# Will this change to a Trainium2 kernel pass its check?

The kernel runs 3 model parts in a row (pe, gru, lumina) on the 8 cores of one Trainium2 chip. It is written with Tile and Bass and kept as a source tree under src/, which a build step joins into one file. The check builds it, runs it in the instruction-level simulator with the race detector on, and compares the outputs with a reference. The source before the change passes.

## The change

~~~diff
--- a/src/common/results.py
+++ b/src/common/results.py
@@ -1,5 +1,4 @@
 from src.common.names import BF, CORES
-RUN = 4096
 class Rows:
     def __init__(self, k, name, rows, width):
         self.name, self.pieces = name, []
@@ -16,10 +15,9 @@
             k.x.arrived(line, key)
         line.e.clobber_nop([line.e.lower_ap(self.buf[:, :, :])])
         line.e.nop().then_inc(self.got, 1)
-    def store(self, k, out, blocks, first):
-        n = CORES * 16
-        dst = out[first * n : (first + blocks) * n, :].rearrange("(i c b) d -> i c (b d)", c=CORES, b=16)
-        src = self.buf[:, 16 * first : 16 * (first + blocks), :].rearrange("c (i b) d -> i c (b d)", b=16)
-        for i in range(blocks):
-            k.nc.sync.dma_start(out=dst[i], in_=src[i], cond=k.pid < 1, max_dma_last_dim=RUN)
+    def store(self, k, out, blocks):
+        dst = out[:, :].rearrange("(i c b) d -> i c (b d)", c=CORES, b=16)
+        src = self.buf[:, :, :].rearrange("c (i b) d -> i c (b d)", b=16)
+        for i in range(0, blocks, 2):
+            k.nc.sync.dma_start(out=dst[i : i + 2], in_=src[i : i + 2], cond=k.pid < 1)
 
--- a/src/schedule.py
+++ b/src/schedule.py
@@ -40,11 +40,11 @@
         k.x.arrived(k.sp, "h2b")
         warm(k, banks.of("warm_wo2"), 12)
         tables.use(k, tables.SILU)
-    y0.store(k, k.outs[0], 10, 0)
-    y1.store(k, k.outs[1], 6, 0)
+    y0.store(k, k.outs[0], 10)
+    y1.store(k, k.outs[1], 6)
     with passage(k, "tail", plan.TAIL_USE, (y2,)):
         mlp_of_lumina.run(k, x2, lambda cols, ready: y2.send(k, 0, 32, sb.l_yn[:, cols], ready, cols=cols))
         k.x.departed(k.pool, k.x.sent)
         y2.arrived(k, k.sp)
-    y2.store(k, k.outs[2], 2, 0)
+    y2.store(k, k.outs[2], 2)
 
~~~

## Review

The diff rewrites the method store in src/common/results.py: pairs of blocks per transfer, no max_dma_last_dim. This read opens that whole file to learn what memory buf is and what stands in arrived before store reads it.

~~~text
$ cat -n src/common/results.py | sed -n '1,40p'
1	from src.common.names import BF, CORES
2	RUN = 4096
3	class Rows:
4	    def __init__(self, k, name, rows, width):
5	        self.name, self.pieces = name, []
6	        self.buf = k.nc.dram_tensor(f"rows_{name}", [CORES, rows, width], BF)
7	        self.got = k.tc.alloc_semaphore(f"got_{name}")
8	    def send(self, k, at, n, src, *ready, cols=slice(None)):
9	        key = f"{self.name}_{at}_{cols.start or 0}"
10	        for line, mark in ready:
11	            k.pool.after(line, mark)
12	        k.x.send(key, self.buf[:, at : at + n, cols], src, repeat="R p f -> S R p f")
13	        self.pieces.append(key)
14	    def arrived(self, k, line):
15	        for key in self.pieces:
16	            k.x.arrived(line, key)
17	        line.e.clobber_nop([line.e.lower_ap(self.buf[:, :, :])])
18	        line.e.nop().then_inc(self.got, 1)
19	    def store(self, k, out, blocks, first):
20	        n = CORES * 16
21	        dst = out[first * n : (first + blocks) * n, :].rearrange("(i c b) d -> i c (b d)", c=CORES, b=16)
22	        src = self.buf[:, 16 * first : 16 * (first + blocks), :].rearrange("c (i b) d -> i c (b d)", b=16)
23	        for i in range(blocks):
24	            k.nc.sync.dma_start(out=dst[i], in_=src[i], cond=k.pid < 1, max_dma_last_dim=RUN)
~~~

Lines 3-24 show buf is a DRAM tensor, that arrived ends with a clobber_nop on it and an increment of got, and that store holds no wait of its own. The third hunk lies in src/schedule.py: in what order do send, arrived and store stand there for y0, y1 and y2, and with what row counts?

~~~text
$ cat -n src/schedule.py | sed -n '1,52p'
1	from concourse import mybir
2	from src.common import banks, tables
3	from src.common.results import Rows
4	from src.common.sections import passage, trunk
5	from src.common.warm import warm
6	from src.gru import layer as gru
7	from src.lumina import enter, plan
8	from src.lumina import layer as lumina
9	from src.lumina import mlp as mlp_of_lumina
10	from src.pe import layer as pe
11	from src.pe import mlp
12	def run(k):
13	    with k.tc.manual_schedule(engines={mybir.EngineType.SP}):
14	        stages(k)
15	def stages(k):
16	    sb = k.sb
17	    y0, y1, y2 = Rows(k, "y0", 160, 1024), Rows(k, "y1", 96, 768), Rows(k, "y2", 32, 1536)
18	    with trunk(k, "trunk"):
19	        y, entry = pe.run(k)
20	        angles = lumina.Angles(k)
21	        g, late, early = gru.run(k, entry, [lambda: None, lambda: lumina.prefetch_late(k)])
22	        x = enter.norm_and_send(k, g, late)
23	    with passage(k, "project", plan.PROJECT_USE, (), (y0, y1)):
24	        ones = enter.blank(k)
25	        wide, narrow = mlp.rows(k, y)
26	        k.pe.after(k.dve, narrow)
27	        angles.make(k)
28	        k.x.arrived(k.pool, enter.NALL[1])
29	        y0.send(k, 0, 128, sb.pe_y0n[:, 0], (k.act, wide))
30	        y0.send(k, 128, 32, sb.pe_y0n[0:32, 1], (k.dve, narrow))
31	        turns, v = lumina.project_heads(k, angles.mark, ones)
32	        y1.send(k, 64, 32, sb.g_y1[0:32, 1], (k.act, late[1]))
33	        y1.send(k, 0, 64, sb.g_y1[0:64, 0], (k.act, early()[1]))
34	    with passage(k, "heads", plan.HEADS_USE):
35	        lumina.weigh_heads(k, turns, v)
36	    with passage(k, "middle", plan.MIDDLE_USE, (y0, y1)):
37	        x2 = lumina.middle(k, x)
38	        for out in (y0, y1):
39	            out.arrived(k, k.sp)
40	        k.x.arrived(k.sp, "h2b")
41	        warm(k, banks.of("warm_wo2"), 12)
42	        tables.use(k, tables.SILU)
43	    y0.store(k, k.outs[0], 10, 0)
44	    y1.store(k, k.outs[1], 6, 0)
45	    with passage(k, "tail", plan.TAIL_USE, (y2,)):
46	        mlp_of_lumina.run(k, x2, lambda cols, ready: y2.send(k, 0, 32, sb.l_yn[:, cols], ready, cols=cols))
47	        k.x.departed(k.pool, k.x.sent)
48	        y2.arrived(k, k.sp)
49	    y2.store(k, k.outs[2], 2, 0)
~~~

src/schedule.py lines 29-49 send y0 160 rows, y1 96, y2 32, run arrived inside passages given (y0, y1) and (y2,), and store after those passages close; 10, 6 and 2 blocks of 16 equal those rows. Line 4 imports passage from src/common/sections.py: what does it do with its results and with got?

~~~text
$ cat -n src/common/sections.py | sed -n '1,50p'
1	from contextlib import contextmanager
2	def trunk(k, name):
3	    return k.tc.tile_critical(name=name)
4	@contextmanager
5	def passage(k, name, uses, rows=(), sends=()):
6	    fin = k.tc.alloc_semaphore(f"fin_{name}")
7	    lines = (k.pe, k.act, k.dve, k.pool)
8	    done = {(fin, len(lines)): [*k.sb.whole(uses), *(r.buf[:, :, :] for r in sends)]}
9	    done |= {(r.got, 1): [r.buf[:, :, :]] for r in rows}
10	    with k.tc.tile_critical(name=name, done=done):
11	        yield
12	        for line in lines:
13	            line.after(line, line.n)
14	            line.e.nop().then_inc(fin, 1)
~~~

src/schedule.py lines 43-49 place the stores outside any passage, so their wait must come from elsewhere. Which lines over the whole of src/ name the semaphore got, the dma_start calls, max_dma_last_dim, the method store, or the constant RUN?

~~~text
$ grep -rnE '\.got\b|dma_start|max_dma_last_dim|\.store\(|\bRUN\b|nc\.sync' src
src/main.py:17:        self.pool, self.sp = Line(tc, nc.gpsimd, "pool"), Line(tc, nc.sync, "sp")
src/pe/load.py:6:        batches[t].load(k.nc.sync, k.sb.pe_x[:, t], k.ins["pe_x"][t * 128 : (t + 1) * 128, :])
src/pe/load.py:9:        batch.load(k.nc.sync, k.sb.pe_angn[:, i], k.ins[name][:, :].rearrange("(t p) d -> p t d", p=128))
src/pe/load.py:14:    batch.load(nc.sync, sb.pe_xo[:, 0], mine[0:1, 0:8].squeeze(0))
src/pe/load.py:15:    batch.load(nc.sync, sb.pe_xo[0:32, 1], mine[0:1, 8:10].squeeze(0))
src/schedule.py:43:    y0.store(k, k.outs[0], 10, 0)
src/schedule.py:44:    y1.store(k, k.outs[1], 6, 0)
src/schedule.py:49:    y2.store(k, k.outs[2], 2, 0)
src/common/sections.py:9:    done |= {(r.got, 1): [r.buf[:, :, :]] for r in rows}
src/common/lines.py:23:        engine.dma_start(out=out, in_=in_).then_inc(self.sem, 16)
src/common/stream.py:14:        self.sp.e.dma_start(out=out, in_=in_).then_inc(self.sems[lane], 16)
src/common/results.py:2:RUN = 4096
src/common/results.py:7:        self.got = k.tc.alloc_semaphore(f"got_{name}")
src/common/results.py:18:        line.e.nop().then_inc(self.got, 1)
src/common/results.py:24:            k.nc.sync.dma_start(out=dst[i], in_=src[i], cond=k.pid < 1, max_dma_last_dim=RUN)
src/common/vectors.py:42:    ins, engine = k.ins, k.nc.sync
~~~

src/common/sections.py line 9 maps got at 1 to the whole buf, so Tile is told when buf is complete; src/ sets max_dma_last_dim in results.py line 24 alone. Where does lib/concourse define that argument and its default?

~~~text
$ grep -rnE 'max_dma_last_dim|MAX_DMA|max_desc|num_descriptors|DMA_.*(MAX|LIMIT)' lib/concourse
(library or docs, not printed)
~~~

The search pointed to lib/concourse/bass_core_rust.pyi line 749, where the argument of that name of balance_dma_aps defaults to the constant MAX_DMA_LAST_DIM, and to line 536 for its type without a value. How is a DMA's last dimension split there, and which shapes are refused?

~~~text
$ cat -n lib/concourse/bass_core_rust.pyi | sed -n '715,775p'
(library or docs, not printed)
~~~

Those lines give the signature of balance_dma_aps and no splitting rule, so the shape question stays open. results.py lines 12-16 lean on k.x.send and k.x.arrived, and grep listed src/common files without the exchange; which semaphores and counts stand behind an arrival before store reads buf?

~~~text
$ cat -n src/common/exchange.py | sed -n '1,50p'
1	class Exchange:
2	    def __init__(self, tc, nc):
3	        self.tc, self.nc = tc, nc
4	        self.left, self.sent = tc.alloc_semaphore("exchange_left"), 0
5	        self.came = {}
6	    def send(self, key, dst, src, behind=None, **pattern):
7	        if behind:
8	            self.arrived(*behind)
9	        sem = self.tc.alloc_semaphore(f"came_{key}")
10	        self.nc.gpsimd.remote_dma_broadcast_einops(dst, src, sem, self.left, **pattern)
11	        self.sent += self.nc.gpsimd.remote_dma_broadcast_local_sem_inc
12	        self.came[key] = (sem, 16)
13	        return self.sent
14	    def gather(self, key, dst, src, behind=None):
15	        return self.send(key, dst, src, behind, repeat="R p f -> S p R f")
16	    def scatter(self, key, dst, src, behind=None):
17	        return self.send(key, dst, src, behind, rearrange="R p S f -> S p R f")
18	    def arrived(self, line, key):
19	        sem, value = self.came[key]
20	        if line.seen.get(key, 0) < value:
21	            line.e.wait_ge(sem, value)
22	            line.seen[key] = value
23	    def departed(self, line, sent):
24	        if line.seen.get("left", 0) < sent:
25	            line.e.wait_ge(self.left, sent)
26	            line.seen["left"] = sent
~~~

exchange.py lines 9-22 give each key its own semaphore with arrival value 16, waited on the line passed in, so the store's arrival guard is outside the diff. Still open is the default DMA run limit: which docs lines speak of the last dimension, descriptor size or a 64 KiB limit?

~~~text
$ grep -rnE 'MAX_DMA_LAST_DIM|last dim|last_dim|64 ?Ki?B|65536|65535|descriptor.*(limit|most|max|size|long)|balance|cond=' docs
(library or docs, not printed)
~~~

The docs search pointed to docs/trainium-docs/engines/05-dma-engines.md lines 154-163 (engines per DMA and the cap on descriptors) and 197 (skipped DMAs with cond), besides docs/SKILL.md line 58. How are 2 by 8 rows treated?

~~~text
$ cat -n docs/trainium-docs/engines/05-dma-engines.md | sed -n '148,202p'
(library or docs, not printed)
~~~

Pairs likely use fewer engines, and the cap on descriptors likely lies far off. The slice of out is gone, so its full row count now decides the split: which lines of src/ define outs, their shapes and pid?

~~~text
$ grep -rnE 'outs\b|\bpid\b|ExternalOutput' src
src/main.py:12:    def __init__(self, tc, ins, outs):
src/main.py:13:        self.tc, self.nc, self.ins, self.outs = tc, tc.nc, ins, outs
src/main.py:14:        self.pid = tc.nc.partition_id()
src/main.py:33:def tile_stack_pe_gru_lumina_kernel(tc, ins, outs):
src/main.py:34:    k = Kern(tc, ins, outs)
src/pe/project.py:65:    outs = [(slice(0, 64), dst[0:64, 0, cols]), (slice(64, 128), dst[0:64, 1, cols])]
src/pe/project.py:69:        (k.dve, before.sin if before else None), sb.pe_t1[:, which, 0:n], sb.pe_t2[:, which, 0:n], outs,
src/pe/load.py:13:    mine = x[bass.ds(k.pid, 1)]
src/schedule.py:43:    y0.store(k, k.outs[0], 10, 0)
src/schedule.py:44:    y1.store(k, k.outs[1], 6, 0)
src/schedule.py:49:    y2.store(k, k.outs[2], 2, 0)
src/common/results.py:24:            k.nc.sync.dma_start(out=dst[i], in_=src[i], cond=k.pid < 1, max_dma_last_dim=RUN)
src/common/rope.py:27:def rotate(k, raw, raw_mark, n, cos, sin, bank, bank_free, t1, t2, outs):
src/common/rope.py:37:    for rows, dst in outs:
~~~

Src/ passes outs in from outside and gives no shapes, so 1280, 768 and 256 rows are likely, inferred from old slices that had to fill each output. The earlier docs search also pointed to lines 522-532 of 05-dma-engines.md: do they show a value for the default run limit?

~~~text
$ cat -n docs/trainium-docs/engines/05-dma-engines.md | sed -n '505,550p'
(library or docs, not printed)
~~~

A value for the default run limit was not shown. Last open matter: how does Tile match a later access to the done regions of tile_critical, by overlap or by exact pattern?

~~~text
$ grep -rnE '\bdone\b.*(region|overlap|semaphore|AP|access|wait|critical)|tile_critical.*done' docs/SKILL.md
(nothing)
~~~

The search of docs/SKILL.md printed nothing, so those lines did not show how Tile matches the done regions; that and the value of the default run limit stay open. The reads otherwise gave unchanged sends, semaphores and store positions.

## Verdict

1. The change moves two blocks per transfer instead of one and drops the 4096 run limit. The calls in src/schedule.py lines 43, 44 and 49 keep their places.
2. Addresses: the old calls passed first = 0, so the whole-tensor patterns name the same elements, provided each output has 128 rows per block. That is likely, since the passing stores had to fill it. Blocks 10, 6 and 2 are even, so no block is missed or repeated; this closes the count.
3. Read before arrival: exchange.py lines 9-22 give each key its own semaphore with a wait at 16; results.py lines 15-18 wait for each piece on SP, then touch buf whole and raise got. sections.py line 9 maps got at 1 to the whole buf. The diff changes none of it. How Tile matches a pair of blocks to that region was not read; overlap is likely, so this stays slightly open.
4. Refusal by shape: a row is 16*1024*2 = 32768 bytes for y0 and 16*1536*2 = 49152 for y2. The source has three dimensions with a contiguous last one. For nc.sync transfers on trn2 the DMA page sets a cap of 65,535 descriptors on each engine, the semaphore's own included; that is likely far away. The default limit itself was not seen, so this risk weighs most; it likely comes out harmless.
5. Fewer engines per transfer likely cost time, not correctness.

Forecast: passes.

## The check

~~~text
tile_stack_pe_gru_lumina.py: 46 modules, 1836 lines
Relative error of output 0 in the simulator: 2.944e-03
Relative error of output 1 in the simulator: 3.911e-03
Relative error of output 2 in the simulator: 4.373e-03
1 passed
~~~

## What the pass rests on

The check passed with relative errors 2.944e-03, 3.911e-03 and 4.373e-03, so the default run limit and the pairing did no harm. Safety likely rests most on the arrival wait in results.py line 15 ahead of clobber_nop and got. Does the check fail when that wait alone goes?

The call k.x.arrived(line, key) in Rows.arrived makes SP wait until each piece's semaphore came reaches 16 before SP touches buf whole and raises got. The paired stores read the rows of two blocks from all 8 sender slots of buf, and got is the mark of its completeness declared to Tile. Without the wait, got can rise while remote writes are still under way, so the touch or the stores should be reported by the race detector as unordered with those writes.

~~~diff
--- a/src/common/results.py
+++ b/src/common/results.py
@@ -12,7 +12,7 @@
         self.pieces.append(key)
     def arrived(self, k, line):
         for key in self.pieces:
-            k.x.arrived(line, key)
+            pass
         line.e.clobber_nop([line.e.lower_ap(self.buf[:, :, :])])
         line.e.nop().then_inc(self.got, 1)
     def store(self, k, out, blocks):
~~~

Data race: RaceCondition on a rows buffer, likely rows_y0, between the SP touch or a store DMA and a remote write. If the bytes are read before they land, another check may speak first.

~~~text
tile_stack_pe_gru_lumina.py: 46 modules, 1836 lines
E   concourse.bass_interp.WorkerRaceCondition: Worker process crashed during simulation: 1 (exit code 1)
E   Worker 1 raised bass_rust.RaceCondition: Multi-core race on rows_y0: prior op issued by core 0, current op issued by core 0 (detected on core 0)
E   READ(rows_y0) without proper synchronization with prior op WRITE(rows_y0) that updates came_y0_0_0 to 2, but this READ only waited on came_y0_0_0 >= 0. The current op is SDMA packets on HWDGE queue of SP (qSPDynamicHW) engines 0,1 (#79 on engine 0).
E   Prior Instruction I-3475 :  PL RemoteDMABroadcastHostgenTriggerAnt wait:S[line_act]>=171 out=[dt.bfloat16@rows_y0_set:[[1, 1], [1, 1277952]]] in=[dt.bfloat16@timed_kernel/pe_y0n_154_set:[[2048, 128], [1, 1024]]] contiguous_bytes=2048 remote_sem=141 remote_sem_name=came_y0_0_0 local_sem_update=SyncUpdate(sync_type='semaphore', id=112, ant_name='exchange_left', update_mode='sem-add-imm', update_value=16, update_reg=None) src_stride_d=0 src_stride_i=262144 src_stride_j=0 dst_stride_s=327680 dst_stride_i=2048 dst_stride_j=0 dim_i=128 dim_j=1 dst_shared=False cce=0 cce_dtype=0 replica_group_size=8 port_peer_only=False  layer=timed_kernel
E   Current Instruction I-3964 :  SP DMACopy wait:S[got_y0]>=1 out=[dt.bfloat16@out_0_set:R[SP_tmp_4457][[16384, 16], [1, 1], [1, 16384]], R64[SP_bcreg1_lo:SP_bcreg1_hi]] in=[dt.bfloat16@rows_y0_set:[[16384, 2], [163840, 8], [1, 16384]], R64[SP_bcreg1_lo:SP_bcreg1_hi]] queue=qSPDynamicHW mode=Copy oob_is_err=False cce_op=AluOpType.bypass single_packet=False ant_dge_precooked=False  update:S[DMAHW0_88]+=16 layer=timed_kernel
E   Prior WRITE AP: PhysicalAccessPattern(ap=[[1024, 128], [1, 1024]], offset=0, dtype=dt.bfloat16, dynamic_ap_info=None, memref='rows_y0', memsetref='rows_y0_set', shape_register=None, bass_ap=None)
E   Current READ AP: PhysicalAccessPattern(ap=[[16384, 2], [163840, 8], [1, 16384]], offset=0, dtype=dt.bfloat16, dynamic_ap_info=None, memref='rows_y0', memsetref='rows_y0_set', shape_register=None, bass_ap=None)
E   Shadow view of prior WRITE:2025
E   Shadow view of current READ:2370
E   Prior Instruction Traceback:
E     File "test_sim_stack_pe_gru_lumina.py", line 1161, in test_tile_stack_pe_gru_lumina
E       _rtest()
E     File "test_sim_stack_pe_gru_lumina.py", line 867, in test_tile_stack_pe_gru_lumina
E       _ret = tile_stack_pe_gru_lumina_kernel(tc, ins, outs)
E     File "src/main.py:35, in tile_stack_pe_gru_lumina_kernel
E       schedule__run(k)
E     File "src/schedule.py:14, in schedule__run
E       schedule__stages(k)
E     File "src/schedule.py:29, in schedule__stages
E       y0.send(k, 0, 128, sb.pe_y0n[:, 0], (k.act, wide))
E     File "src/common/results.py:11, in send
E       k.x.send(key, self.buf[:, at : at + n, cols], src, repeat="R p f -> S R p f")
E     File "src/common/exchange.py:10, in send
E       self.nc.gpsimd.remote_dma_broadcast_einops(dst, src, sem, self.left, **pattern)
E     File "concourse/bass.py", line 830, in remote_dma_broadcast_einops
E   Current Instruction Traceback:
E     File "test_sim_stack_pe_gru_lumina.py", line 1161, in test_tile_stack_pe_gru_lumina
E       _rtest()
E     File "test_sim_stack_pe_gru_lumina.py", line 867, in test_tile_stack_pe_gru_lumina
E       _ret = tile_stack_pe_gru_lumina_kernel(tc, ins, outs)
E     File "src/main.py:35, in tile_stack_pe_gru_lumina_kernel
E       schedule__run(k)
E     File "src/schedule.py:14, in schedule__run
E       schedule__stages(k)
E     File "src/schedule.py:43, in schedule__stages
E       y0.store(k, k.outs[0], 10)
E     File "src/common/results.py:22, in store
E       k.nc.sync.dma_start(out=dst[i : i + 2], in_=src[i : i + 2], cond=k.pid < 1)
E   caused by RuntimeError: in instruction I-3964: OpDebugInfo(OpDebugInfoData { op_name: None, tensorizer_id: None, filename: Some("tile_stack_pe_gru_lumina.py"), lineno: Some(151), bass_funcname: Some("common_results__Rows.store"), kernel_name: Some("test_tile_stack_pe_gru_lumina:timed_kernel"), 
1 failed
~~~

## Why

In src/common/results.py each dma_start of store now copies two blocks instead of one and sets no run limit; the waits ahead of the stores stay. Rows.arrived makes SP wait until the came semaphore of each piece reaches 16 and then raises got, which src/common/sections.py line 9 lists for buf. This version passed. With those came waits taken out, the paired y0 store still waited for got_y0 >= 1, yet the check reported RaceCondition on rows_y0 against the remote write counted by came_y0_0_0. The report names that one pair; the runs do not isolate y1, y2, the clobber_nop, the done entry, the pairing or the dropped limit. In these runs the stores held where got rose behind the came waits, and the y0 store raced where got rose without them.

Read before the verdict: src/common/results.py:1-40, src/schedule.py:1-52, src/common/sections.py:1-50, lib/concourse/bass_core_rust.pyi:715-775, src/common/exchange.py:1-50, docs/trainium-docs/engines/05-dma-engines.md:148-202, docs/trainium-docs/engines/05-dma-engines.md:505-550.
